# Will this change to a Trainium2 kernel pass its check?

The kernel runs 3 model parts in a row (loftr, citri, dsdec) on the 8 cores of one Trainium2 chip. It is written with Tile and Bass and kept as a source tree under src/, which a build step joins into one file. The check builds it, runs it in the instruction-level simulator with the race detector on, and compares the outputs with a reference. The source before the change passes.

## The change

~~~diff
--- a/src/common/exchange.py
+++ b/src/common/exchange.py
@@ -51,4 +51,19 @@
     store = k.nc.sync.dma_start(out=out[:, :], in_=every[:, :], cond=k.nc.sync.partition_id() == 0, max_dma_last_dim=512)
     order = mybir.DependencyInfo(mybir.DependencyClass.NoSync, mybir.DependencyReason.DATA)
     k.tc.add_manual_dep(store.ins, behind.name, order, reason="behind the loads")
+def debug(k, dbg, loc):
+    pool = k.nc.gpsimd
+    for arm in pool.switch_core_id(n=CHIP_ARMS):
+        rank = arm.logical % 8
+        if rank:
+            t = target(arm, 0)
+            n = bin(t["dma_engine_mask"]).count("1")
+            pool.remote_sem_update(remote_sem=dbg[rank], local_sem=loc, **t)
+            pool.wait_ge(loc, n)
+            for j in range(1, 8):
+                pool.nop().then_inc(dbg[j], 1)
+def debug_wait(k, dbg, engine):
+    for j in range(1, 8):
+        engine.wait_ge(dbg[j], 1)
+        engine.nop()
 
--- a/src/schedule.py
+++ b/src/schedule.py
@@ -118,10 +118,21 @@
 def run(k):
     n = first(k)
     state.gather(k)
+    k.tc.no_sync_barrier()
+    dbg = [[k.tc.alloc_semaphore(f"dbg{e}_{j}", fresh=True) for j in range(8)] for e in range(2)]
+    loc = [k.tc.alloc_semaphore(f"dloc{e}") for e in range(2)]
+    with k.tc.tile_critical(name="dbg", done={(k.mark[7], 1): [k.a.vr3[:]]}):
+        exchange.debug(k, dbg[0], loc[0])
+        k.nc.gpsimd.keepalive_nop([k.nc.gpsimd.lower_ap(k.a.vr3[:])])
+        k.nc.gpsimd.nop().then_inc(k.mark[7], 1)
+        exchange.debug_wait(k, dbg[0], k.nc.scalar)
+    k.tc.no_sync_barrier()
     n = second(k, n)
     gate.gather(k)
     k.tc.no_sync_barrier()
     with k.tc.tile_critical(name="rows", done={(k.mark[10], 1): [k.y0[:, :], k.a.y0r[:]]}):
+        exchange.debug(k, dbg[1], loc[1])
+        exchange.debug_wait(k, dbg[1], k.nc.scalar)
         out.send(k, k.y0[:, :], (), k.far[0], k.sent[0], k.own[0])
         k.nc.gpsimd.nop().then_inc(k.mark[10], 1)
     n = third(k, n)
~~~

## Review

The diff adds debug and debug_wait to src/common/exchange.py, using target, CHIP_ARMS, remote_sem_update and semaphores local to each core. In the whole file around that hunk, how do the existing exchanges pick their targets, count their increments and wait on their semaphores?

~~~text
$ cat -n src/common/exchange.py | sed -n '1,60p'
1	from concourse import mybir
2	from concourse.libnrt import ArmIdentity
3	from concourse.replica_groups import get_dma_mask_from_physical
4	CHIP_ARMS = 128
5	EVERY = [list(range(8))]
6	def broadcast(tc, *moves):
7	    with tc.collective(replica_groups=EVERY, shared_outs=[dst for dst, _, _ in moves], sems=len(moves)) as cc:
8	        incs = [cc.remote_dma_broadcast_einops(dst, src, remote_sem=recv, **pattern) for (dst, src, pattern), recv in zip(moves, cc.sems)]
9	        for (dst, _, _), recv, inc in zip(moves, cc.sems, incs):
10	            cc.wait_inc(recv, inc, acquire=[dst])
11	GATHER = dict(repeat="R p f -> S p R f")
12	ARMS = 128
13	EVERY = [list(range(8))]
14	def broadcast(tc, *moves):
15	    with tc.collective(replica_groups=EVERY, shared_outs=[dst for dst, _, _ in moves], sems=len(moves)) as cc:
16	        incs = [cc.remote_dma_broadcast_einops(dst, src, remote_sem=recv, **pattern) for (dst, src, pattern), recv in zip(moves, cc.sems)]
17	        for (dst, _, _), recv, inc in zip(moves, cc.sems, incs):
18	            cc.wait_inc(recv, inc, acquire=[dst])
19	GATHER = dict(repeat="R p f -> S p R f")
20	def target(arm, rank, arms):
21	    pa = arms[arm.logical - arm.logical % 8 + rank]
22	    return dict(pid=pa.pnc, routing_id=pa.rid, dma_engine_mask=get_dma_mask_from_physical(arm.pa.phys, pa.phys))
23	ARMS = [ArmIdentity(k, n=CHIP_ARMS) for k in range(CHIP_ARMS)]
24	BY_CORE = {arm.logical: arm for arm in ARMS}
25	def target(arm, rank):
26	    pa = BY_CORE[arm.logical - arm.logical % 8 + rank].pa
27	    return dict(pid=pa.pnc, routing_id=pa.rid, dma_engine_mask=get_dma_mask_from_physical(arm.pa.phys, pa.phys))
28	def engines(arm):
29	    return bin(target(arm, 0)["dma_engine_mask"]).count("1")
30	def arrivals(count):
31	    (total,) = {sum(engines(BY_CORE[c + r]) for r in range(1, 8)) for c in range(0, CHIP_ARMS, 8)}
32	    return total * count
33	def to_rank0(k, places, ready, far, sent):
34	    pool = k.nc.gpsimd
35	    for arm in pool.switch_core_id(n=CHIP_ARMS):
36	        rank = arm.logical % 8
37	        if rank:
38	            for sem, value in ready:
39	                pool.wait_ge(sem, value)
40	            for dst, src in places[rank]:
41	                pool.remote_dma(dst, src, remote_sem=far, local_sem=sent, **target(arm, 0))
42	            pool.wait_ge(sent, engines(arm) * len(places[rank]))
43	            pool.nop().then_inc(far, arrivals(len(places[rank])))
44	def landed(k, every, far, count, own, mark):
45	    sp = k.nc.sync
46	    sp.clobber_nop([sp.lower_ap(every[:, :])])
47	    for sem, value in ((far, arrivals(count)), own):
48	        sp.wait_ge(sem, value)
49	    sp.nop().then_inc(mark, 1)
50	def store(k, every, out, behind):
51	    store = k.nc.sync.dma_start(out=out[:, :], in_=every[:, :], cond=k.nc.sync.partition_id() == 0, max_dma_last_dim=512)
52	    order = mybir.DependencyInfo(mybir.DependencyClass.NoSync, mybir.DependencyReason.DATA)
53	    k.tc.add_manual_dep(store.ins, behind.name, order, reason="behind the loads")
~~~

The file shows target picks a DMA mask per rank, to_rank0 waits for the full engines count, and landed waits for arrivals, while debug_wait waits for 1. The schedule hunk is next: what surrounds state.gather, the rows critical section, k.mark[7] and k.a.vr3?

~~~text
$ cat -n src/schedule.py | sed -n '80,150p'
80	        n = load3.pads(k, n)
81	        stream.run(k, load3.LAT[4], load3.fourth(k, (k.pe, e.pe)))
82	        n = q = query3.project(k, n, k.mark[2])
83	        n = query3.absorb(k, n, k.mark[3])
84	        n = o = out2.own(k, n)
85	        n = cache.latents(k, n, 3, ((2, 3, 4), (5, 6, 0)), ((k.act, q.act), (k.dve, q.dve), (k.mark[2], 1), (k.mark[3], 2)))
86	        n = cache.rotary(k, n, (7, 3, 5))
87	        n = out2.turn(k, n, o.dve)
88	        close(k, n, k.fin[2])
89	    return n
90	def fourth(k, n):
91	    with section(k, 3, "01234567", "ident eps qall qpad kvall latn lsq gc krt turn latT rotT lat0 P smx PT lat ctxT wuv wupg wdown3 fall y1r",
92	                 (4, 1, k.a.mixs[:]), (8, 1, k.y0[:, :]), rows=k.y1):
93	        n = final.blank(k, n)
94	        n = p = attend.pack(k, n)
95	        stream.run(k, load3.WUP, load3.fifth(k, (k.dve, p.dve)))
96	        out2.send(k, k.y1[:, :], (), k.far[1], k.sent[1], k.own[1])
97	        exchange.landed(k, k.y0, k.far[0], 3, (k.own[0], 48), k.mark[8])
98	        k.nc.tensor.wait_ge(k.act, p.act)
99	        k.nc.tensor.wait_ge(k.dve, p.dve)
100	        n = a = attend.scores(k, n, 0, 1)
101	        n = b = attend.scores(k, n, 1, 1)
102	        n = latent.run(k, n, k.small[10])
103	        k.nc.tensor.wait_ge(k.dve, n.dve)
104	        n = c = attend.scores(k, n, 0, 0)
105	        n = d = attend.scores(k, n, 1, 0)
106	        shifted = []
107	        for t, counts in enumerate(((a.pe, c.pe), (b.pe, d.pe))):
108	            n = softmax.shift(k, n, attend.spans(k, t), k.a.smx[:, t, :], SCALE, counts)
109	            shifted.append(n.dve)
110	        for t in range(2):
111	            n = w = attend.weights(k, n, t, shifted[t])
112	            n = e = softmax.divide(k, n, k.a.P[:, t, :], k.a.smx[:, t, :], w.act)
113	            n = attend.turn(k, n, t, e.dve)
114	        n = attend.context(k, n, k.small[10])
115	        n = attend.mix(k, n, k.mark[4])
116	        close(k, n, k.fin[3])
117	    return n
118	def run(k):
119	    n = first(k)
120	    state.gather(k)
121	    n = second(k, n)
122	    gate.gather(k)
123	    k.tc.no_sync_barrier()
124	    with k.tc.tile_critical(name="rows", done={(k.mark[10], 1): [k.y0[:, :], k.a.y0r[:]]}):
125	        out.send(k, k.y0[:, :], (), k.far[0], k.sent[0], k.own[0])
126	        k.nc.gpsimd.nop().then_inc(k.mark[10], 1)
127	    n = third(k, n)
128	    query3.scatter(k)
129	    n = fourth(k, n)
130	    ffn3.gather_mix(k)
131	    with section(k, 4, "4", "wo3 mixall", (5, 1, k.a.os[:]), (9, 1, k.y1[:, :])) as here:
132	        n = ffn3.oproj(k, n, k.mark[5])
133	        exchange.landed(k, k.y1, k.far[1], 2, (k.own[1], 32), k.mark[9])
134	        close(k, n, k.fin[4])
135	    exchange.store(k, k.y0, k.outs[0], here)
136	    exchange.store(k, k.y1, k.outs[1], here)
137	    ffn3.gather_o(k)
138	    with section(k, 5, "235", "oall x3 xn xnq vc3 xg2 ones11 eps r4 wgate wupg gt ut tt", (6, 1, k.a.hid3[:])):
139	        n = ffn3.norm(k, n)
140	        n = ffn3.gate(k, n, k.mark[6])
141	        close(k, n, k.fin[5])
142	    ffn3.gather_hidden(k)
143	    with section(k, 6, "014", "hidall wdown3 fall fs xn y2T y2r ident"):
144	        n = d = ffn3.down(k, n)
145	        final.send(k, d)
146	        n = final.total(k, n)
147	        close(k, n, k.fin[6])
148	    k.nc.sync.dma_start(out=k.outs[2][:, :], in_=k.a.y2r[:])
~~~

The lines show rows holding out.send and the increment of k.mark[10], after gate.gather; where k.mark[7] and k.a.vr3 are used was not in them. The debug hunk calls remote_sem_update: which files define it, and do those lines give its count?

~~~text
$ grep -rnE remote_sem_update lib/concourse
(library or docs, not printed)
~~~

The schedule hunk releases k.mark[7] with k.a.vr3 in the done of the section dbg, and neither is explained by the schedule lines read. Which lines of src write or read vr3, and which increment or wait on mark[7]?

~~~text
$ grep -rnE 'vr3|mark\[7\]|mark\b.*=|k\.mark\b' src
src/schedule.py:14:    done = {(k.fin[i], CLOSERS): k.a.pick(names, banks) + ([rows[:, :]] if rows else [])} | {(k.mark[m], value): [tensor] for m, value, tensor in ready}
src/schedule.py:18:                 "vr2 vr2b vc2 gl vr3 gc csb", (0, 4, k.a.ssend[:])):
src/schedule.py:30:        n = kv.state(k, n, k.mark[0])
src/schedule.py:43:                 "wdown wsq wex y0c y0o y0r vr3 vc3 csb cs turn ub mu2 c2 c2q rs3 h3 gb2 hid2 yT ysum ysb wq3 wkv wuk wukT lat latT qs qpad lat0 PT wuv wo3",
src/schedule.py:66:        n = gate.squeeze(k, n, k.mark[1])
src/schedule.py:82:        n = q = query3.project(k, n, k.mark[2])
src/schedule.py:83:        n = query3.absorb(k, n, k.mark[3])
src/schedule.py:85:        n = cache.latents(k, n, 3, ((2, 3, 4), (5, 6, 0)), ((k.act, q.act), (k.dve, q.dve), (k.mark[2], 1), (k.mark[3], 2)))
src/schedule.py:97:        exchange.landed(k, k.y0, k.far[0], 3, (k.own[0], 48), k.mark[8])
src/schedule.py:115:        n = attend.mix(k, n, k.mark[4])
src/schedule.py:124:    with k.tc.tile_critical(name="rows", done={(k.mark[10], 1): [k.y0[:, :], k.a.y0r[:]]}):
src/schedule.py:126:        k.nc.gpsimd.nop().then_inc(k.mark[10], 1)
src/schedule.py:132:        n = ffn3.oproj(k, n, k.mark[5])
src/schedule.py:133:        exchange.landed(k, k.y1, k.far[1], 2, (k.own[1], 32), k.mark[9])
src/schedule.py:140:        n = ffn3.gate(k, n, k.mark[6])
src/common/arena.py:17:    ("vr3", [32, 128], BF), ("vc3", [128, 32], F32), ("turn", [64, 64], BF), ("gc", [6, 512], BF), ("cs", [64, 2], F32), ("csb", [64, 2], BF),
src/common/arena.py:58:    def put(mark, base, items, room=None):
src/common/arena.py:62:        marks[mark] = end
src/common/kernel.py:20:        self.mark = [tc.alloc_semaphore(f"mark{i}") for i in range(11)]
src/dsdec/load.py:6:    consts.rows(sp, k.small[3], a.vr3, [ins["dsdec_g_a"], ins["dsdec_g_m"]])
src/dsdec/load.py:13:    return consts.turn(k, n, k.a.vr3, 32, 7, k.a.vc3[:])
~~~

The grep on remote_sem_update pointed, among others, to lib/concourse/bass.py:788, tile.py:1217-1237 and a comment at bass_interp.py:1545, and did not show its count. vr3 appears in both first and second name lists, src/schedule.py:18 and 43. How do the sections open and close, and where does mark 7 appear?

~~~text
$ cat -n src/schedule.py | sed -n '1,79p'
1	from src.citri import conv, ffn, gate
2	from src.citri import load as load2
3	from src.citri import norm as norm2
4	from src.citri import out as out2
5	from src.common import consts, exchange, softmax, stream
6	from src.common.kernel import CLOSERS, START, close
7	from src.dsdec import attend, cache, final, latent
8	from src.dsdec import ffn as ffn3
9	from src.dsdec import load as load3
10	from src.dsdec import query as query3
11	from src.dsdec.config import SCALE
12	from src.loftr import kv, load, mlp, norm, oproj, out, query, state
13	def section(k, i, banks, names, *ready, rows=None):
14	    done = {(k.fin[i], CLOSERS): k.a.pick(names, banks) + ([rows[:, :]] if rows else [])} | {(k.mark[m], value): [tensor] for m, value, tensor in ready}
15	    return k.tc.tile_critical(name=f"section{i}", done=done)
16	def first(k):
17	    with section(k, 0, "01234567", "ident ones5 ones10 ones11 e0 eps edge x vr1 vr1b brow vc1 xh st1 mv1 rs1 hT neg ek kk vv qT sn sd wk wv wq wo wmup wmdown "
18	                 "vr2 vr2b vc2 gl vr3 gc csb", (0, 4, k.a.ssend[:])):
19	        load.start(k)
20	        n = consts.fixed(k, START)
21	        k.nc.tensor.wait_ge(k.dve, 1)
22	        consts.warm(k, 3, 60)
23	        n = h = norm.first(k, n)
24	        n = p = kv.project(k, n, 0, h)
25	        n = h = norm.second(k, n)
26	        n = kv.counts(k, n)
27	        n = kv.activate(k, n, 0, p.pe)
28	        n = p = kv.project(k, n, 1, h)
29	        n = kv.activate(k, n, 1, p.pe)
30	        n = kv.state(k, n, k.mark[0])
31	        n = query.project(k, n)
32	        n = load2.taps(k, n)
33	        n = load2.columns(k, n)
34	        n = load.columns(k, n)
35	        n = consts.means(k, n)
36	        n = state.blank(k, n)
37	        consts.warm(k, 3, 24)
38	        close(k, n, k.fin[0])
39	    return n
40	def second(k, n):
41	    a = k.a
42	    with section(k, 1, "01234567", "ident e0 ones5 ones10 eps edge sall sn sd qT neg mixT x brow wo x1b mu1 c1 c1q rs2 h2 gb1 vc1 vc2 diag wmup hid1 wmdown wup "
43	                 "wdown wsq wex y0c y0o y0r vr3 vc3 csb cs turn ub mu2 c2 c2q rs3 h3 gb2 hid2 yT ysum ysb wq3 wkv wuk wukT lat latT qs qpad lat0 PT wuv wo3",
44	                 (1, 3, a.e2s[:])):
45	        n = load3.columns(k, n)
46	        n = mlp.bias(k, n)
47	        n = norm2.bias(k, n)
48	        n = conv.diagonals(k, n, range(8))
49	        n = t = state.total(k, n)
50	        n = q = query.mix(k, n)
51	        n = o = oproj.run(k, n)
52	        n = mlp.norm(k, n)
53	        n = u = mlp.up(k, n)
54	        n = load3.turn(k, n)
55	        n = mlp.down(k, n)
56	        stream.run(k, load2.WUP, load2.second(k, t.pe, (q.pe, o.pe, u.pe, n.pe)))
57	        n = conv.edges(k, n)
58	        n = c = conv.run(k, n)
59	        n = r = out.turn(k, n)
60	        n = load3.blank(k, n)
61	        n = norm2.run(k, n, c.pe)
62	        n = u = ffn.up(k, n)
63	        stream.run(k, load3.WQ, load3.third(k, u.pe))
64	        n = out.copy(k, n, r.pe)
65	        n = ffn.down(k, n)
66	        n = gate.squeeze(k, n, k.mark[1])
67	        n = cache.keys(k, n)
68	        n = cache.latents(k, n, 0, ((3, 5, 7), (4, 6, 1)), ((k.act, n.act), (k.dve, n.dve)))
69	        consts.warm(k, 0, 20)
70	        close(k, n, k.fin[1])
71	    return n
72	def third(k, n):
73	    a = k.a
74	    with section(k, 2, "01234567", "ident ones5 eps e2r sq sqb vc2 gl wex x3f x3 yT y0o y1T y1r x3q xg vc3 r3 r3c ones10 wq3 wkv qn qr turn wukT lat rot latT rotT "
75	                 "wgate wupg", (2, 1, a.kvs[:]), (3, 2, a.qs[:])):
76	        n = e = gate.excite(k, n)
77	        consts.warm(k, 0, 16)
78	        n = gate.forward(k, n)
79	        n = query3.norm(k, n)
~~~

The sections' mark indices are listed in the printed lines: lines 18 to 140 of src/schedule.py do not name mark 7. vr3 is in both lists, and the new done names it too. Which lib lines define remote_sem_update, and do they say what it increments?

~~~text
$ grep -rnE 'def remote_sem_update|def remote_dma\b|class SemaphoreRace|sem.*race|imprecise|ambiguous|partial.*(incre|wait)|any (subset|order)' lib/concourse
(library or docs, not printed)
~~~

The grep pointed to lib/concourse/race_detector.pyi:42, the class SemaphoreRace, and bass_core_rust.pyi:255, a stub; neither showed a count. docs may give the rule for waits met by part of the increments: which pages speak of a semaphore race or of remote_sem_update?

~~~text
$ grep -rnE 'remote_sem_update|[Ss]emaphore race|SemaphoreRace|local_sem|race detector|per engine|dma_engine_mask' docs
(library or docs, not printed)
~~~

The docs lines that came back gave no rule on a wait met by part of the increments. race_detector.pyi:42 was named by the grep of lib/concourse before that one: what makes a semaphore race, and does the stub distinguish wait values below the full count?

~~~text
$ cat -n lib/concourse/race_detector.pyi | sed -n '1,80p'
(library or docs, not printed)
~~~

The stub shows a SemaphoreRace class and an optional remote_dma_id on ResolvedSyncUpdate, but lines 1 to 80 give no rule on part counts. The diff allocates dbg with fresh=True and dloc without; which lib lines define alloc_semaphore's fresh, and which tell what a wait below the full count of a sprayed send proves?

~~~text
$ grep -rnE 'fresh: bool|fresh=|``fresh|remote_dma_id|SemaphoreRace\b|(partial|full) (count|total)|num_engines|bit_count\(\)' lib/concourse/tile.py
(library or docs, not printed)
~~~

Only a comment at lib/concourse/tile.py:358 about fresh semaphores came back, so neither alloc_semaphore's fresh nor the sprayed rule was shown. An earlier grep pointed to tile.py:1217-1287, the data-less send: how many increments does it bring?

~~~text
$ cat -n lib/concourse/tile.py | sed -n '1217,1290p'
(library or docs, not printed)
~~~

Those tile.py lines pass remote_sem_alloc_barrier_wait and issue_order_token, which the new raw call omits; they give no increment count. src/common/kernel.py:20 was shown to allocate mark: how are far and sent allocated there, are they fresh, and is an entry barrier placed?

~~~text
$ cat -n src/common/kernel.py | sed -n '1,60p'
1	from collections import namedtuple
2	from src.common.arena import Arena
3	from src.common.ops import BF
4	Counts = namedtuple("Counts", "pe act dve pool")
5	START = Counts(0, 0, 0, 0)
6	RING = 8
7	class Kernel:
8	    def __init__(self, tc, ins, outs):
9	        self.tc, self.nc, self.ins, self.outs = tc, tc.nc, ins, outs
10	        self.a = Arena(tc.nc)
11	        self.pe, self.act, self.dve, self.pool = (tc.alloc_semaphore(f"at_{n}") for n in Counts._fields)
12	        self.ring = [tc.alloc_semaphore(f"ring{i}") for i in range(RING)]
13	        self.small = [tc.alloc_semaphore(f"small{i}") for i in range(12)]
14	        self.fin = [tc.alloc_semaphore(f"fin{i}") for i in range(9)]
15	        self.far = [tc.alloc_semaphore(f"far{i}", fresh=True) for i in range(3)]
16	        self.sent = [tc.alloc_semaphore(f"sent{i}") for i in range(3)]
17	        self.own = [tc.alloc_semaphore(f"own{i}") for i in range(2)]
18	        self.y0 = tc.nc.dram_tensor("y0_every", [1280, 512], BF)
19	        self.y1 = tc.nc.dram_tensor("y1_every", [1024, 1024], BF)
20	        self.mark = [tc.alloc_semaphore(f"mark{i}") for i in range(11)]
21	def close(k, n, fin):
22	    nc = k.nc
23	    for engine, sem, count in ((nc.tensor, k.pe, n.pe), (nc.scalar, k.act, n.act), (nc.vector, k.dve, n.dve), (nc.gpsimd, k.pool, n.pool)):
24	        engine.wait_ge(sem, count)
25	        engine.nop().then_inc(fin, 1)
26	CLOSERS = 4
~~~

kernel.py:15 allocates far with fresh=True and sent without, as the diff does for dbg and loc, and lines 8 to 20 place no entry barrier. debug_wait's threshold of 1 against several engines remains open: which lib lines state what a wait met by part of a DMA's increments proves?

~~~text
$ grep -rnE 'SemaphoreRace|some of (its|the|a) (engines|queues|increments|DMA)|(all|every) of (its|the) (engines'"'"'|increments)|(partial|intermediate) (value|count|increment)|each (engine|queue)('"'"'s)? (adds|increments|increment)|one increment per (engine|queue)|increments? (of|from) (each|every|different|several)|set bit|by the number of engines' lib/concourse
(library or docs, not printed)
~~~

The last grep's pattern matched unrelated lines and did not show what a partly met wait proves, so that rule stays open. mark[7] appears in no ready tuple printed. What stays open is that rank 0 waits for 1 on dbg[rank], while the sender waits for n on its loc. Does the run report that wait?

## Verdict

1. The change adds two token exchanges: after state.gather in a section dbg, and at the start of rows. Ranks 1 to 7 each send remote_sem_update to rank 0's dbg[rank], wait on loc for n, then add 1 to their own dbg[1] to dbg[7]. The Activation engine of each core waits for 1 on all seven.
2. Before, run called state.gather, section 1, gate.gather, a barrier and out.send in this order (src/schedule.py:118-126). The change leaves these calls in that order and adds a barrier before dbg and one after it.
3. Memory: debug moves no data. vr3 is also in the lists of sections 0 and 1 (lines 18 and 43), and the new done carries it with mark[7], which no printed ready tuple names. An overlap there is unlikely.
4. Deadlock: the Pool of ranks 1 to 7 waits on its own loc, not on rank 0, so no cycle is visible. That loc reaches n was not read in lib/.
5. Allocation: dbg is fresh like far (src/common/kernel.py:15), loc is plain like sent (line 16); the semaphore limit was not read and stays open.
6. The heaviest risk is the threshold. landed waits for arrivals, the full sum over engines (exchange.py:30-32 and 47-48). debug_wait asks for 1, while the mask's n engines likely bring n increments to rank 0's dbg[rank]. Different increments could meet that wait, and nothing awaits the remainder. The detector's rule was not found, so this is open and weighed as a likely semaphore race.

Forecast: semaphore race.

## The check

~~~text
tile_stack_loftr_citri_dsdec.py: 34 modules, 1432 lines
E   concourse.bass_interp.WorkerRaceCondition: Worker process crashed during simulation: 1 (exit code 1)
E   Worker 1 raised bass_rust.SemaphoreRace: Activation (I-1736) waits for semaphore $155 dbg0_1 >= 1, which can be met part-way through core 1 (I-627) (incremented it to 16): on hardware the wait may pass before all of it has landed.
1 failed
~~~

## Finding the cause

The run reported the wait: Activation on worker 1 asks dbg0_1 >= 1 while core 1's I-627 raises it to 16. exchange.py:28-32 counts engines from the mask built by get_dma_mask_from_physical: where is that function defined, so that the count of each rank can be read?

~~~text
$ grep -rnE 'def get_dma_mask_from_physical' lib/concourse
(library or docs, not printed)
~~~

The grep pointed to lib/concourse/libnrt.py:702 for get_dma_mask_from_physical. How many engines does its mask hold, and does that number differ between the seven senders of one chip, which a shared threshold would need to know?

~~~text
$ cat -n lib/concourse/libnrt.py | sed -n '660,735p'
(library or docs, not printed)
~~~

libnrt.py:690-709 show the mask depends on the endpoints' rid and se_id, through a Fabric rule in Rust; the number of engines was not shown. Which lib lines state the size of that mask for two cores of one chip?

~~~text
$ grep -rnE 'def get_dma_mask|dma_engine_mask.*(16|popcount|0x)|0xFFFF|mask.*(same chip|intra|SE-sibling)|engines? (of|in) (the|its) (dma_engine_)?mask' lib/concourse
(library or docs, not printed)
~~~

The grep pointed to kernels/custom_comms/rdh_allgather.py:210, which says that hostgen brings one remote increment for each engine in the mask, and to libnrt.py:522. Before the patch takes a threshold per sender: which mask does the code around libnrt.py:522 give for which endpoints?

~~~text
$ cat -n lib/concourse/libnrt.py | sed -n '490,540p'
(library or docs, not printed)
~~~

The earlier output named only dbg0_1 and the first worker to raise; the other workers' reports may be in the log. Which semaphores and cores does check.log name?

~~~text
$ grep -rnE 'dbg|dloc|SemaphoreRace|incremented' check.log
30:bass_rust.SemaphoreRace: Activation (I-1736) waits for semaphore $155 dbg0_1 >= 1, which can be met part-way through core 1 (I-627) (incremented it to 16): on hardware the wait may pass before all of it has landed.
45:E   Worker 1 raised bass_rust.SemaphoreRace: Activation (I-1736) waits for semaphore $155 dbg0_1 >= 1, which can be met part-way through core 1 (I-627) (incremented it to 16): on hardware the wait may pass before all of it has landed.
~~~

check.log lines 30 and 45 repeat the same single report and name no other semaphore; libnrt.py:521-522 gives a full mask of 16 engines but not which endpoints take it. The patch makes each wait and each local stand-in equal to the sender's engine count. Does the check then pass, or name another hazard?

The message names Activation I-1736 on worker 1, which waits for dbg0_1 >= 1, and I-627 on core 1, which brings that semaphore to 16. In debug of src/common/exchange.py, remote_sem_update sends from rank 1 with the mask of target(arm, 0), and each engine in the mask adds one to dbg[1] on rank 0. The new line engine.wait_ge(dbg[j], 1) in debug_wait can pass at the first of those 16 increments, with the other 15 still on the way. The same line is used for all seven senders and both sets. On ranks 1 to 7 the local stand-in adds just 1, so the stand-in has to rise with the threshold, or those cores would wait for ever.

~~~diff
--- a/src/common/exchange.py
+++ b/src/common/exchange.py
@@ -51,6 +51,9 @@
     store = k.nc.sync.dma_start(out=out[:, :], in_=every[:, :], cond=k.nc.sync.partition_id() == 0, max_dma_last_dim=512)
     order = mybir.DependencyInfo(mybir.DependencyClass.NoSync, mybir.DependencyReason.DATA)
     k.tc.add_manual_dep(store.ins, behind.name, order, reason="behind the loads")
+def tokens(rank):
+    (count,) = {engines(BY_CORE[c + rank]) for c in range(0, CHIP_ARMS, 8)}
+    return count
 def debug(k, dbg, loc):
     pool = k.nc.gpsimd
     for arm in pool.switch_core_id(n=CHIP_ARMS):
@@ -61,9 +64,9 @@
             pool.remote_sem_update(remote_sem=dbg[rank], local_sem=loc, **t)
             pool.wait_ge(loc, n)
             for j in range(1, 8):
-                pool.nop().then_inc(dbg[j], 1)
+                pool.nop().then_inc(dbg[j], tokens(j))
 def debug_wait(k, dbg, engine):
     for j in range(1, 8):
-        engine.wait_ge(dbg[j], 1)
+        engine.wait_ge(dbg[j], tokens(j))
         engine.nop()
 
~~~

The check likely passes: each wait on rank 0 then needs the whole send of one rank, and ranks 1 to 7 meet the same value from their own Pool. A mask size that differs between chips for one rank would instead stop the build in tokens.

~~~text
tile_stack_loftr_citri_dsdec.py: 34 modules, 1435 lines
Relative error of output 0 in the simulator: 2.718e-03
Relative error of output 1 in the simulator: 3.209e-03
Relative error of output 2 in the simulator: 4.540e-03
1 passed
~~~

The fix was run again with one part left out at a time (lines of the changed kernel):
- src/common/exchange.py:54: needed; without it: E   NameError: name 'tokens' is not defined
- src/common/exchange.py:64: needed; without it: E   concourse.bass_interp.DeadlockException: Deadlock detected!
- src/common/exchange.py:67: needed; without it: E   concourse.bass_interp.WorkerRaceCondition: Worker process crashed during simulation: 1 (exit code 1)

## Why

In the new debug of src/common/exchange.py each of ranks 1 to 7 sends remote_sem_update to dbg[rank] on rank 0, while debug_wait let Activation go on at dbg[j] >= 1. The run raised SemaphoreRace: dbg0_1 >= 1 could be met part-way through core 1's I-627, which raised it to 16. The patch set wait and local stand-in to tokens(j), the sender's engine count, and the check passed. Without the new wait (line 67) worker 1 crashed again with a race condition; without the new stand-in (line 64) the run deadlocked. The report names only dbg0_1, so the runs do not isolate the other senders or the second set.

In these runs a wait for 1 on a send worth 16 failed, whereas full-count waits with equal local stand-ins, as in landed with to_rank0 and in the patch, held.

Read before the verdict: src/common/exchange.py:1-60, src/schedule.py:80-150, src/schedule.py:1-79, lib/concourse/race_detector.pyi:1-80, lib/concourse/tile.py:1217-1290, src/common/kernel.py:1-60.
